# Will this change to a Trainium2 kernel pass its check?

The kernel runs 3 model parts in a row (beit, qwen317, starcoder3) on the 8 cores of one Trainium2 chip. It is written with Tile and Bass and kept as a source tree under src/, which a build step joins into one file. The check builds it, runs it in the instruction-level simulator with the race detector on, and compares the outputs with a reference. The source before the change passes.

## The change

~~~diff
--- a/src/common/sems.py
+++ b/src/common/sems.py
@@ -1,6 +1,6 @@
 from types import SimpleNamespace
 LOADS = 10
-EXCHANGES = 35
+EXCHANGES = 32
 def take(tc):
     one = tc.alloc_semaphore
     many = lambda name, n: [one(f"{name}{i}") for i in range(n)]
--- a/src/order/front.py
+++ b/src/order/front.py
@@ -30,7 +30,7 @@
         (5, "p"): finish(7, (4,), 16),
     }
     at, ends = b_attn.run(k, at, (3, 4, 0, 1, 2), {3: (0, (3,)), 4: (1, (4,)), 1: (2, (0, 1))}, between, turned[-1])
-    b_attn.send(k, 33, (2,), ends[2])
+    b_attn.send(k, 30, (2,), ends[2])
     return at
 def handover(k, at):
     nc, s, t = k.nc, k.s, k.t
@@ -63,7 +63,7 @@
     at = b_mlp.turn(k, at, 1, four)
     at, step = b_mlp.enter_finish(k, at, (0, 1), 32, step)
     b_mlp.gather(k, 4, (0, 1), step)
-    at = b_mlp.enter_sum(k, at, (33,), (2,), 0)
+    at = b_mlp.enter_sum(k, at, (30,), (2,), 0)
     step = at.dve
     at = b_mlp.down(k, at, 4, 1, turned4, 1)
     b_mlp.send(k, 6, (4,), (at.w - 1,))
@@ -74,7 +74,7 @@
     warm(k, at.n, 4)
     at = q_tok.arrive(k, at, 0, 8, 16)
     at, step = b_mlp.enter_finish(k, at, (2,), 0, step)
-    b_mlp.gather(k, 34, (2,), step)
+    b_mlp.gather(k, 31, (2,), step)
     b_mlp.table(k)
     zero = at.n
     at = b_mlp.up(k, at, 0, 4)
--- a/src/order/qwen.py
+++ b/src/order/qwen.py
@@ -19,7 +19,9 @@
     at = q_qkv.turn(k, at, 0)
     at = b_mlp.down(k, at, 0, 2, turned0, 2, (1,))
     at = q_attn.score(k, at, 0, n)
+    n = at.n
     at = q_qkv.product(k, at, 1, 9)
+    stream.issue(k, star.loads(k, 0, (s.pn, n + 1)), 6)
     n = at.n
     at = q_attn.turn(k, at, 0, u)
     turned1 = at.n
@@ -38,26 +40,27 @@
     at = q_attn.score(k, at, 1, n)
     b_mlp.table(k)
     two = at.n
-    at = b_mlp.up(k, at, 2, 34)
+    at = b_mlp.up(k, at, 2, 31)
     b_mlp.activate(k, 4, two, turned0)
     norm.table(k)
+    at = q_tok.enter_sum(k, at, 0, 10)
     n = at.n
     at = q_attn.turn(k, at, 1, u + 2)
     turned2 = at.n
     at = b_mlp.turn(k, at, 4, two)
+    at = q_tok.enter_finish(k, at, 0, 13)
     at = q_attn.mix(k, at, 1, n)
     n = at.n - 1
-    at = q_tok.enter_sum(k, at, 0, 10)
-    at = q_attn.project(k, at, 1, n, 11, lambda at: q_tok.enter_finish(k, at, 0, 13))
+    at = q_attn.project(k, at, 1, n, 11)
     done = (s.pw, 2 * at.w)
-    at = b_mlp.down(k, at, 2, 4, turned2, 33)
+    at = b_mlp.down(k, at, 2, 4, turned2, 30)
     return at, done, at.w - 1
 def mlp(k, at, attention_done, beit_down):
     nc, s = k.nc, k.s
     nc.sync.wait_ge(*attention_done)
     stream.issue(k, qwen.loads(k, 4, ((s.got[13], 16), None)), 6)
-    stream.issue(k, star.loads(k, 0, (s.sent[14], 16)), 6)
-    stream.issue(k, star.loads(k, 1, (s.sent[15], 16)), 6)
+    stream.issue(k, star.loads(k, 1, (s.sent[14], 16)), 6)
+    stream.issue(k, star.loads(k, 2, (s.sent[15], 16)), 6)
     step, turned = [at], []
     def turn(m, made):
         def stage():
@@ -80,9 +83,9 @@
     w = at.w
     for h in range(2):
         q_mlp.block(k, w, w, 1, 0, h, 14)
-    stream.issue(k, star.loads(k, 2, (s.pw, 2 * w + 2)), 6)
-    stream.issue(k, star.loads(k, 3, (s.sent[17], 16)), 6)
-    stream.issue(k, star.loads(k, 4, (s.pw, 2 * w + 4)), 6)
+    stream.issue(k, star.loads(k, 3, (s.pw, 2 * w + 2)), 6)
+    stream.issue(k, star.loads(k, 4, (s.sent[17], 16)), 6)
+    stream.issue(k, star.loads(k, 5, (s.pw, 2 * w + 4)), 6)
     norm.table(k)
     n = at.n
     step[0] = s_tok.arrive_sum(k, q_tok.leave(k, at, 0, 15), 0, n)
--- a/src/order/star.py
+++ b/src/order/star.py
@@ -20,9 +20,6 @@
             step[0] = more(s_mlp.turn(k, step[0], m, made, 1))
             nc.tensor.wait_ge(s.fn[n % 4], n // 4 + 1)
         return stage
-    def arrive(at):
-        n = at.n
-        return s_tok.arrive_sum(k, q_tok.leave(k, at, 1, 16), 1, n)
     w = at.w
     s_mlp.block(k, w, 0, 0, 17)
     s_mlp.block(k, w, 0, 1, 17, turn(0, w))
@@ -31,15 +28,13 @@
         for x in (15, 16):
             eng.wait_ge(s.sent[x], 16)
     nc.gpsimd.wait_ge(s.credit[1], 16)
-    y1_done = (s.fn[(step[0].n + 1) % 4], (step[0].n + 1) // 4 + 1)
-    at = s_mlp.down(k, step[0]._replace(w=w + 1), 0, 0, turned[0], 21, between=rest(0, w, arrive))
-    at = step[0]._replace(w=at.w)
-    at = s_mlp.down(k, at, 0, 1, turned[0], 22, (0,))
-    at = s_tok.arrive_center(k, at, 1)
-    at = s_mlp.down(k, at, 0, 1, turned[0], 22, (1,))
-    at = s_mlp.down(k, at, 0, 2, turned[0], 23, (0,))
-    at = s_tok.arrive_finish(k, at, 1, 18)
-    at = s_mlp.down(k, at, 0, 2, turned[0], 23, (1,))
+    n = step[0].n
+    y1_done = (s.fn[n % 4], n // 4 + 1)
+    step[0] = s_tok.arrive_sum(k, q_tok.leave(k, step[0], 1, 16), 1, n)
+    at = s_mlp.down(k, step[0]._replace(w=w + 1), 0, 0, turned[0], 21, between=rest(0, w, lambda at: s_tok.arrive_center(k, at, 1)))
+    at = s_tok.arrive_finish(k, step[0]._replace(w=at.w), 1, 18)
+    for i in (1, 2):
+        at = s_mlp.down(k, at, 0, i, turned[0], 21 + i)
     at = b_mlp.leave(k, at, (12,), REST, 0)
     at = rows(k, at, t.qy[:], t.qrows[:32, :2048], y1_done, (by_act, by_dve))
     n = at.n - 2
@@ -48,21 +43,25 @@
     nc.scalar.copy(t.qrows[:32, 2048:], t.qrows[:32, :1024]).then_inc(s.res2, 1)
     for n in range(at.n - 3, at.n):
         nc.gpsimd.wait_ge(s.fn[n % 4], n // 4 + 1)
-    first.send(k, [((), 19, first.rows_of(k.y[0]), t.brows[:]), ((), 20, first.rows_of(k.y[1]), t.qrows[:32, :2048])])
+    landed(k, nc.tensor, "sbias")
+    nc.tensor.wait_ge(s.res2, 1)
+    gates = []
+    for i in (0, 1):
+        at, gate = s_tok.leave(k, at, 0, i, 21 + i)
+        gates.append(gate)
+    first.send(k, [((), 19, first.rows_of(k.y[0]), t.brows[:]), ((), 20, first.rows_of(k.y[1]), t.qrows[:32, :2048]), s_tok.piece(k, 0, gates)])
     w = at.w
     step[0] = at
     s_mlp.block(k, w, 1, 0, 18)
     s_mlp.block(k, w, 1, 1, 18, turn(1, w))
-    landed(k, nc.tensor, "sbias")
-    nc.tensor.wait_ge(s.res2, 1)
     at = s_mlp.down(k, step[0]._replace(w=w + 1), 1, 0, turned[1], 24, between=rest(1, w))
     at = step[0]._replace(w=at.w)
     for i in (1, 2):
         at = s_mlp.down(k, at, 1, i, turned[1], 24 + i)
-    pieces = []
-    for m in range(2):
-        for i in range(3):
-            at, piece = s_tok.leave(k, at, m, i, 21 + 3 * m + i, 27 + 3 * m + i)
-            pieces.append(piece)
-    first.send(k, pieces)
+    gates = []
+    for m, i in ((0, 2), (1, 0), (1, 1), (1, 2)):
+        at, gate = s_tok.leave(k, at, m, i, 21 + 3 * m + i)
+        gates.append(gate)
+    nc.gpsimd.wait_ge(s.sent[26], 16)
+    first.send(k, [s_tok.piece(k, 1, gates[:3]), s_tok.piece(k, 2, gates[3:])])
 
--- a/src/order/start.py
+++ b/src/order/start.py
@@ -23,6 +23,6 @@
     stream.issue(k, qwen.loads(k, 0))
     stream.issue(k, beit.mlp_loads(k))
     stream.issue(k, qwen.loads(k, 1, (None, (s.sent[0], 16))), 4)
-    stream.issue(k, qwen.loads(k, 2, ((s.got[33], 16),)), 5)
+    stream.issue(k, qwen.loads(k, 2, ((s.got[30], 16),)), 5)
     stream.issue(k, qwen.loads(k, 3, ((s.got[9], 16), (s.sent[10], 16))), 6)
 
--- a/src/schedule.py
+++ b/src/schedule.py
@@ -15,7 +15,7 @@
         done = {(k.s.end, 4): [v[:] for n, v in vars(t).items() if n[:4] != "sout" and n not in star_plan.UNDER_OUT] + [psum[:, :]]}
         done |= {(k.s.got[24], 16): [getattr(t, n)[:] for n in star_plan.UNDER_OUT]}
         done |= {(k.s.got[19 + i], first.LANDED): [k.y[i][:, :]] for i in range(2)}
-        done |= {(k.s.got[27 + i], first.LANDED): [getattr(t, f"sout{i}")[:]] for i in range(6)}
+        done |= {(k.s.got[27 + i], first.LANDED): [getattr(t, f"sout{i}")[:]] for i in range(3)}
         with tc.tile_critical(name="layers", done=done):
             start.begin(k)
             at = front.attention(k)
@@ -27,13 +27,13 @@
         with tc.If(nc.sync.partition_id() == 0):
             for i in range(2):
                 nc.sync.dma_start(outs[i][:, :], k.y[i][:, :])
-            for m in range(2):
-                for i in range(3):
-                    nc.sync.dma_start(outs[2][128 * m:128 * m + 128, 1024 * i:1024 * i + 1024], getattr(t, f"sout{3 * m + i}")[:])
+            for i, row, col, n in star_plan.OUTPUTS:
+                a = sum(x[3] for x in star_plan.OUTPUTS if x[0] == i and x[1:] < (row, col, n))
+                nc.sync.dma_start(outs[2][row:row + 128, col:col + n], getattr(t, f"sout{i}")[:, a:a + n])
 def finish(k):
     nc, s = k.nc, k.s
     for x in range(sems.EXCHANGES):
-        nc.gpsimd.wait_ge(s.sent[x], first.SENT if x in (19, 20, *range(27, 33)) else 16)
+        nc.gpsimd.wait_ge(s.sent[x], first.SENT if x in (19, 20, 27, 28, 29) else 16)
     for c in range(2):
         nc.gpsimd.wait_ge(s.credit_sent[c], 16)
     for eng in (nc.tensor, nc.scalar, nc.vector, nc.gpsimd):
--- a/src/starcoder3/mlp.py
+++ b/src/starcoder3/mlp.py
@@ -11,7 +11,7 @@
     bank, cols = wide(k, w)[:, a:b], slice(a, b)
     if h == 0:
         nc.tensor.wait_ge(s.got[x], 16)
-        landed(k, nc.tensor, "sup0", "sup1")
+        landed(k, nc.tensor, "sup0", "sup1", "sup2")
         nc.tensor.wait_ge(s.fw[w % 2], 2 * (w // 2))
     left, right, first = lambda j: (t.shall0, t.shall1)[m][:, :, j], lambda j: up_weight(k, j, cols), 0
     if between is not None:
--- a/src/starcoder3/plan.py
+++ b/src/starcoder3/plan.py
@@ -17,18 +17,20 @@
     *stack(Q + 61_440, 6, 7, ("shidt", [128, 2, 768], BF)),
     *stack(A + 42_752, 7, 7, ("srows", [16, 6, 1024], BF)),
     *stack(Q + 73_728, 7, 7, ("sgot", [128, 2, 3072], BF)),
-    *stack(arena.BEIT_W, 7, 7, *((f"sout{i}", [128, 1024], BF) for i in range(6))),
+    *stack(arena.BEIT_W, 7, 7, *((f"sout{i}", [128, 1024 * n], BF) for i, n in enumerate((2, 3, 1)))),
 ]
+OUTPUTS = ((0, 0, 0, 2048), (1, 0, 2048, 1024), (1, 128, 0, 2048), (2, 128, 2048, 1024))
 UNDER_OUT = ("qact", "qhr", "qhidt", "bqkv_w", "bo_w", "bup_w", "bdown_w", "sup1_w")
 def loads(k, part, gate):
     up, t = k.ins["starcoder3_w_up"], k.t
-    if part == 0:
-        yield "sup0", [d for h in range(2) for d in by_features(t.sup0_w[:, 8 * h:8 * h + 8, :], up, h)], gate
-    elif part == 1:
-        yield "sup1", by_features(t.sup1_w, up, 2), gate
+    if part < 2:
+        chunks = [d for h in range(2) for d in by_features(t.sup0_w[:, 8 * h:8 * h + 8, :], up, h)]
+        yield f"sup{part}", (chunks[:10], chunks[10:])[part], gate
+    elif part == 2:
+        yield "sup2", by_features(t.sup1_w, up, 2), gate
         yield "sbias", [(t.qrows[32:33, :], k.ins["starcoder3_b_down"][:].unsqueeze(0))], None
     else:
-        i = part - 2
+        i = part - 3
         yield f"sdown{i}", by_rows(getattr(t, f"sdown{i}_w"), k.ins["starcoder3_w_down"], i, 0), gate
 def up_weight(k, j, cols):
     return k.t.sup0_w[:, j, cols] if j < 16 else k.t.sup1_w[:, j - 16, cols]
--- a/src/starcoder3/tokens.py
+++ b/src/starcoder3/tokens.py
@@ -22,7 +22,7 @@
     nc.gpsimd.wait_ge(s.nd, at.dve)
     exchange.gather(k, x, spread((t.shall0, t.shall1)[m][:]), t.shs[:, own, :].rearrange("p (m t) c -> p m (t c)", t=16))
     return at
-def leave(k, at, m, i, x_in, x_out):
+def leave(k, at, m, i, x_in):
     nc, s, t, w = k.nc, k.s, k.t, at.w
     nc.tensor.wait_ge(s.fw[w % 2], 2 * (w // 2))
     for last in (False, True):
@@ -38,6 +38,8 @@
     for h in range(2):
         half = slice(512 * h, 512 * h + 512)
         (by_act if h else by_dve)(k, t.srows[:, 3 * m + i, half], wide(k, w)[:16, half], (s.pw, 2 * w + 1 + h), s.fw[w % 2])
-    piece = [(s.fw[w % 2], 2 * (w // 2) + 2)], x_out, first.tokens_of(getattr(t, f"sout{3 * m + i}")), t.srows[:, 3 * m + i, :]
-    return at._replace(w=w + 1), piece
+    return at._replace(w=w + 1), (s.fw[w % 2], 2 * (w // 2) + 2)
+def piece(k, i, gates):
+    a, b = ((0, 2), (2, 5), (5, 6))[i]
+    return gates, 27 + i, first.tokens_of(getattr(k.t, f"sout{i}")), k.t.srows[:, a:b, :].rearrange("p i f -> p (i f)")
 
~~~

## Review

The diff reorders parts of src/order/star.py: the leave calls (0,0) and (0,1) move ahead of the second block, and the wait on "sbias" and s.res2 moves with them. What do the lines of src/order/star.py before the change order around rows, down and leave?

~~~text
$ cat -n src/order/star.py | sed -n '1,70p'
1	from src.beit import mlp as b_mlp
2	from src.beit.config import REST
3	from src.common import first, norm
4	from src.common.evac import by_act, by_dve
5	from src.common.rows import rows
6	from src.common.stream import landed
7	from src.qwen317 import tokens as q_tok
8	from src.starcoder3 import mlp as s_mlp, tokens as s_tok
9	def mlp(k, at):
10	    nc, s, t = k.nc, k.s, k.t
11	    step, turned = [at], []
12	    def turn(m, made):
13	        def stage():
14	            turned.append(step[0].n)
15	            step[0] = s_mlp.turn(k, step[0], m, made, 0)
16	        return stage
17	    def rest(m, made, more=lambda at: at):
18	        def stage():
19	            n = step[0].n
20	            step[0] = more(s_mlp.turn(k, step[0], m, made, 1))
21	            nc.tensor.wait_ge(s.fn[n % 4], n // 4 + 1)
22	        return stage
23	    def arrive(at):
24	        n = at.n
25	        return s_tok.arrive_sum(k, q_tok.leave(k, at, 1, 16), 1, n)
26	    w = at.w
27	    s_mlp.block(k, w, 0, 0, 17)
28	    s_mlp.block(k, w, 0, 1, 17, turn(0, w))
29	    norm.table(k)
30	    for eng in (nc.scalar, nc.vector):
31	        for x in (15, 16):
32	            eng.wait_ge(s.sent[x], 16)
33	    nc.gpsimd.wait_ge(s.credit[1], 16)
34	    y1_done = (s.fn[(step[0].n + 1) % 4], (step[0].n + 1) // 4 + 1)
35	    at = s_mlp.down(k, step[0]._replace(w=w + 1), 0, 0, turned[0], 21, between=rest(0, w, arrive))
36	    at = step[0]._replace(w=at.w)
37	    at = s_mlp.down(k, at, 0, 1, turned[0], 22, (0,))
38	    at = s_tok.arrive_center(k, at, 1)
39	    at = s_mlp.down(k, at, 0, 1, turned[0], 22, (1,))
40	    at = s_mlp.down(k, at, 0, 2, turned[0], 23, (0,))
41	    at = s_tok.arrive_finish(k, at, 1, 18)
42	    at = s_mlp.down(k, at, 0, 2, turned[0], 23, (1,))
43	    at = b_mlp.leave(k, at, (12,), REST, 0)
44	    at = rows(k, at, t.qy[:], t.qrows[:32, :2048], y1_done, (by_act, by_dve))
45	    n = at.n - 2
46	    at = rows(k, at, t.by[:], t.brows[:], (s.nd, at.dve), (by_dve,))
47	    nc.scalar.wait_ge(s.fn[n % 4], n // 4 + 1)
48	    nc.scalar.copy(t.qrows[:32, 2048:], t.qrows[:32, :1024]).then_inc(s.res2, 1)
49	    for n in range(at.n - 3, at.n):
50	        nc.gpsimd.wait_ge(s.fn[n % 4], n // 4 + 1)
51	    first.send(k, [((), 19, first.rows_of(k.y[0]), t.brows[:]), ((), 20, first.rows_of(k.y[1]), t.qrows[:32, :2048])])
52	    w = at.w
53	    step[0] = at
54	    s_mlp.block(k, w, 1, 0, 18)
55	    s_mlp.block(k, w, 1, 1, 18, turn(1, w))
56	    landed(k, nc.tensor, "sbias")
57	    nc.tensor.wait_ge(s.res2, 1)
58	    at = s_mlp.down(k, step[0]._replace(w=w + 1), 1, 0, turned[1], 24, between=rest(1, w))
59	    at = step[0]._replace(w=at.w)
60	    for i in (1, 2):
61	        at = s_mlp.down(k, at, 1, i, turned[1], 24 + i)
62	    pieces = []
63	    for m in range(2):
64	        for i in range(3):
65	            at, piece = s_tok.leave(k, at, m, i, 21 + 3 * m + i, 27 + 3 * m + i)
66	            pieces.append(piece)
67	    first.send(k, pieces)
~~~

The printed lines show that rows takes its first gate from y1_done, that the scalar engine copies into t.qrows[:32, 2048:] at line 48, and that all six leave calls follow the second block. Those calls come from s_tok, imported at line 8. Which banks, waits and increments do leave and the arrive functions of src/starcoder3/tokens.py use?

~~~text
$ cat -n src/starcoder3/tokens.py | sed -n '1,60p'
1	from src.common import exchange, first, norm
2	from src.common.arena import wide
3	from src.common.evac import by_act, by_dve
4	from src.common.types import OP
5	from src.qwen317.plan import vec
6	from src.qwen317.tokens import spread
7	from src.starcoder3.config import EPS, WIDTH
8	def arrive_sum(k, at, m, n):
9	    nc, s, t = k.nc, k.s, k.t
10	    own = slice(16 * m, 16 * m + 16)
11	    nc.gpsimd.wait_ge(s.fn[n % 4], n // 4 + 1)
12	    nc.gpsimd.tensor_copy(t.sx[:, own, 16:], t.qy[:, own, :8]).then_inc(s.res, 1)
13	    nc.vector.tensor_copy(t.sx[:, own, :16], t.qy[:, own, :]).then_inc(s.nd, 1)
14	    nc.vector.wait_ge(s.res, m + 1)
15	    return norm.ln_sum(k, at._replace(dve=at.dve + 1), t.sx[:, own, :])
16	def arrive_center(k, at, m):
17	    return norm.ln_center(k, at, k.t.sx[:, 16 * m:16 * m + 16, :], WIDTH)
18	def arrive_finish(k, at, m, x):
19	    nc, s, t = k.nc, k.s, k.t
20	    own = slice(16 * m, 16 * m + 16)
21	    at = norm.ln_finish(k, at, vec(k, "starcoder3_g_m"), vec(k, "starcoder3_b_m"), WIDTH, EPS, t.shs[:, own, :])
22	    nc.gpsimd.wait_ge(s.nd, at.dve)
23	    exchange.gather(k, x, spread((t.shall0, t.shall1)[m][:]), t.shs[:, own, :].rearrange("p (m t) c -> p m (t c)", t=16))
24	    return at
25	def leave(k, at, m, i, x_in, x_out):
26	    nc, s, t, w = k.nc, k.s, k.t, at.w
27	    nc.tensor.wait_ge(s.fw[w % 2], 2 * (w // 2))
28	    for last in (False, True):
29	        if last:
30	            nc.tensor.wait_ge(s.got[x_in], 16)
31	        for h in range(2):
32	            bank = wide(k, w)[:16, 512 * h:512 * h + 512]
33	            cols = slice(1024 * i + 512 * h, 1024 * i + 512 * h + 512)
34	            if last:
35	                nc.tensor.matmul(bank, t.sel[:], t.sgot[:, m, cols], start=False, stop=True).then_inc(s.pw, 1)
36	            else:
37	                nc.tensor.matmul(bank, t.pick[:, 16 * m:16 * m + 16], t.qrows[:, cols], start=True, stop=False)
38	    for h in range(2):
39	        half = slice(512 * h, 512 * h + 512)
40	        (by_act if h else by_dve)(k, t.srows[:, 3 * m + i, half], wide(k, w)[:16, half], (s.pw, 2 * w + 1 + h), s.fw[w % 2])
41	    piece = [(s.fw[w % 2], 2 * (w // 2) + 2)], x_out, first.tokens_of(getattr(t, f"sout{3 * m + i}")), t.srows[:, 3 * m + i, :]
42	    return at._replace(w=w + 1), piece
~~~

The lines show that leave multiplies t.pick into a wide bank from t.qrows and adds t.sgot once s.got[x_in] is reached; its only wait ahead of the t.qrows read is the s.fw one at line 27. Line 5 of src/order/star.py imports rows. Which engine writes which columns of t.qrows, and does s.res2 follow them all?

~~~text
$ cat -n src/common/rows.py | sed -n '1,40p'
1	from src.common.arena import narrow16
2	def rows(k, at, y, out, ready, copies):
3	    nc, s = k.nc, k.s
4	    _, t, c = y.shape
5	    nc.tensor.wait_ge(*ready)
6	    for h in range(c // 8):
7	        n = at.n + h
8	        nc.tensor.wait_ge(s.fn[n % 4], n // 4)
9	        for j in range(8):
10	            last = nc.tensor.transpose(narrow16(k, n)[:t, j * 128:j * 128 + 128], y[:, :, h * 8 + j], k.t.ident[:])
11	        last.then_inc(s.pn, 1)
12	        copies[h % 2](k, out[:, h * 1024:h * 1024 + 1024].rearrange("t (p j) -> t p j", j=8),
13	                      narrow16(k, n)[:t, :].rearrange("t (j p) -> t p j", j=8), (s.pn, n + 1), s.fn[n % 4])
14	    return at._replace(n=at.n + c // 8)
~~~

Lines 12-13 of src/common/rows.py show that the copies alternate: columns 0-1023 of t.qrows go by by_act and 1024-2047 by by_dve, each signalling its own s.fn slot, while s.res2 follows the first slot by line 47 of src/order/star.py. Hazards named: (a) t.qrows columns 1024-2047 read by leave, (b) the tile sup0_w loaded early over a Qwen tile, (c) sout sizes over other tiles, (d) reordered waits that block, (e) counts and exchange numbers. For (a): what do by_act and by_dve wait on and increment?

~~~text
$ cat -n src/common/evac.py | sed -n '1,40p'
1	def by_act(k, out, bank, full, free):
2	    k.nc.scalar.wait_ge(*full)
3	    k.nc.scalar.copy(out, bank).then_inc(free, 1)
4	def by_dve(k, out, bank, full, free):
5	    k.nc.vector.wait_ge(*full)
6	    k.nc.vector.tensor_copy(out, bank).then_inc(free, 1)
~~~

Hazard (a) also turns on which instructions touch s.res2 and t.qrows anywhere, and hazard (b) on who uses the sup0 tile; line 57 of src/order/star.py is the tensor wait on s.res2. Which lines of src/ name res2, qrows, sup0 or sup1?

~~~text
$ grep -rnE 'res2|qrows|sup0|sup1|brows' src
src/starcoder3/tokens.py:37:                nc.tensor.matmul(bank, t.pick[:, 16 * m:16 * m + 16], t.qrows[:, cols], start=True, stop=False)
src/starcoder3/mlp.py:14:        landed(k, nc.tensor, "sup0", "sup1")
src/starcoder3/plan.py:9:    *stack(Q, 4, 7, ("sup0_w", [128, 16, 768], BF)),
src/starcoder3/plan.py:10:    *stack(arena.BEIT_W + 12_288, 5, 7, ("sup1_w", [128, 8, 768], BF)),
src/starcoder3/plan.py:22:UNDER_OUT = ("qact", "qhr", "qhidt", "bqkv_w", "bo_w", "bup_w", "bdown_w", "sup1_w")
src/starcoder3/plan.py:26:        yield "sup0", [d for h in range(2) for d in by_features(t.sup0_w[:, 8 * h:8 * h + 8, :], up, h)], gate
src/starcoder3/plan.py:28:        yield "sup1", by_features(t.sup1_w, up, 2), gate
src/starcoder3/plan.py:29:        yield "sbias", [(t.qrows[32:33, :], k.ins["starcoder3_b_down"][:].unsqueeze(0))], None
src/starcoder3/plan.py:34:    return k.t.sup0_w[:, j, cols] if j < 16 else k.t.sup1_w[:, j - 16, cols]
src/qwen317/plan.py:18:    *stack(A + 62_720, 5, 9, ("qrows", [33, 3072], BF)),
src/common/sems.py:18:        res=one("res"), res2=one("res2"),
src/order/star.py:44:    at = rows(k, at, t.qy[:], t.qrows[:32, :2048], y1_done, (by_act, by_dve))
src/order/star.py:46:    at = rows(k, at, t.by[:], t.brows[:], (s.nd, at.dve), (by_dve,))
src/order/star.py:48:    nc.scalar.copy(t.qrows[:32, 2048:], t.qrows[:32, :1024]).then_inc(s.res2, 1)
src/order/star.py:51:    first.send(k, [((), 19, first.rows_of(k.y[0]), t.brows[:]), ((), 20, first.rows_of(k.y[1]), t.qrows[:32, :2048])])
src/order/star.py:57:    nc.tensor.wait_ge(s.res2, 1)
src/beit/plan.py:30:    *stack(arena.ACTS + 60_160, 5, 9, ("brows", [80, 1024], BF)),
~~~

Hazards (a) and (d) need what the tensor engine waits on in s_mlp.down and s_mlp.turn, which stand before rows in the printed src/order/star.py. Which waits and exchanges does src/starcoder3/mlp.py put there, and on which engine?

~~~text
$ cat -n src/starcoder3/mlp.py | sed -n '1,75p'
1	from src.common import exchange, project
2	from src.common.arena import wide
3	from src.common.matmul import accumulate, accumulate_begin
4	from src.common.stream import landed
5	from src.common.types import AF
6	from src.starcoder3.config import CHUNKS
7	from src.starcoder3.plan import up_weight
8	def block(k, w, m, h, x, between=None):
9	    nc, s, t = k.nc, k.s, k.t
10	    a, b = (0, 512, 768)[h:h + 2]
11	    bank, cols = wide(k, w)[:, a:b], slice(a, b)
12	    if h == 0:
13	        nc.tensor.wait_ge(s.got[x], 16)
14	        landed(k, nc.tensor, "sup0", "sup1")
15	        nc.tensor.wait_ge(s.fw[w % 2], 2 * (w // 2))
16	    left, right, first = lambda j: (t.shall0, t.shall1)[m][:, :, j], lambda j: up_weight(k, j, cols), 0
17	    if between is not None:
18	        first = CHUNKS // 2
19	        accumulate_begin(k, bank, left, right, first)
20	        between()
21	    accumulate(k, bank, left, right, CHUNKS, t.srow[:, cols], first).then_inc(s.pw, 1)
22	    nc.scalar.wait_ge(s.pw, 2 * w + 1 + h)
23	    nc.scalar.activation(t.shr[:, m, cols], bank, AF.Gelu_apprx_tanh).then_inc(s.fw[w % 2], 1)
24	def turn(k, at, m, made, piece):
25	    project.turn(k, at.n, k.t.shr[:, m, :], (range(4), range(4, 6))[piece], k.t.shidt[:, m, :], (k.s.fw[made % 2], 2 * (made // 2) + 1 + piece))
26	    return at._replace(n=at.n + 1)
27	def down(k, at, m, i, turned, x, halves=(0, 1), between=None):
28	    nc, s, t, w = k.nc, k.s, k.t, at.w
29	    weight, piece = getattr(t, f"sdown{i}_w"), slice(1024 * i, 1024 * i + 1024)
30	    if 0 in halves:
31	        landed(k, nc.tensor, f"sdown{i}")
32	        nc.tensor.wait_ge(s.fn[turned % 4], turned // 4 + 1)
33	    project.down(k, w, lambda c: t.shidt[:, m, c * 128:c * 128 + 128], lambda c, cols: weight[:, c, cols], 6,
34	                 t.spart[:, m, piece], halves=halves, early=4 * (between is not None), between=between)
35	    if 1 in halves:
36	        nc.gpsimd.wait_ge(s.fw[w % 2], 2 * (w // 2) + 2)
37	        exchange.scatter(k, x, t.sgot[:, m:m + 1, piece], t.spart[:, m:m + 1, piece])
38	    return at._replace(w=w + (1 in halves))
~~~

The lines show that by_act and by_dve signal one slot of s.fn each, and the complete list for s.res2 holds one increment, at src/order/star.py:48, gated by the first slot alone. Still open for (a) is the s.fw chain. Next, hazards (b) and (c): at which offsets and phases do the stacks of Q and BEIT_W lie, given sup0_w at Q in src/starcoder3/plan.py:9?

~~~text
$ grep -rnE 'stack\(|^ *(Q|A|E|P|BEIT_W|ACTS|W|[A-Z_]+) = |def stack|def wide|def narrow|psum' src
src/main.py:2:ALL = ("core_a", "core_b", "hbm")
src/starcoder3/config.py:1:WIDTH = 3072
src/starcoder3/config.py:2:CHUNKS = WIDTH // 128
src/starcoder3/config.py:3:EPS = 1
src/starcoder3/plan.py:6:ROWS = [
src/starcoder3/plan.py:7:    *stack(14_848, 0, 9, ("srow", [1, 768], BF)),
src/starcoder3/plan.py:8:    *stack(17_664, 0, 9, ("pick", [33, 32], BF)),
src/starcoder3/plan.py:9:    *stack(Q, 4, 7, ("sup0_w", [128, 16, 768], BF)),
src/starcoder3/plan.py:10:    *stack(arena.BEIT_W + 12_288, 5, 7, ("sup1_w", [128, 8, 768], BF)),
src/starcoder3/plan.py:11:    *stack(Q + 24_576, 6, 7, *((f"sdown{i}_w", [128, 6, 1024], BF) for i in range(3))),
src/starcoder3/plan.py:12:    *stack(A + 10_240, 5, 6, ("shall0", [128, 128, 24], BF)),
src/starcoder3/plan.py:13:    *stack(A + 24_576, 5, 7, ("shall1", [128, 128, 24], BF)),
src/starcoder3/plan.py:14:    *stack(A + 37_376, 5, 7, ("sx", [128, 32, 24], F32), ("shs", [128, 32, 24], BF)),
src/starcoder3/plan.py:15:    *stack(Q + 86_016, 6, 7, ("shr", [128, 2, 768], BF)),
src/starcoder3/plan.py:16:    *stack(A, 7, 7, ("spart", [128, 2, 3072], BF)),
src/starcoder3/plan.py:17:    *stack(Q + 61_440, 6, 7, ("shidt", [128, 2, 768], BF)),
src/starcoder3/plan.py:18:    *stack(A + 42_752, 7, 7, ("srows", [16, 6, 1024], BF)),
src/starcoder3/plan.py:19:    *stack(Q + 73_728, 7, 7, ("sgot", [128, 2, 3072], BF)),
src/starcoder3/plan.py:20:    *stack(arena.BEIT_W, 7, 7, *((f"sout{i}", [128, 1024], BF) for i in range(6))),
src/starcoder3/plan.py:22:UNDER_OUT = ("qact", "qhr", "qhidt", "bqkv_w", "bo_w", "bup_w", "bdown_w", "sup1_w")
src/qwen317/config.py:2:SCALE = 0.088388348
src/qwen317/config.py:3:EPS = 0
src/qwen317/plan.py:5:VECTORS = ("qwen317_g_a", "qwen317_g_m", "starcoder3_g_m", "starcoder3_b_m")
src/qwen317/plan.py:6:STARTS = (0, 16, 32, 56, 80)
src/qwen317/plan.py:7:A = arena.ACTS
src/qwen317/plan.py:8:ROWS = [
src/qwen317/plan.py:9:    *stack(4_160, 0, 9, ("qvec", [128, 80], BF), ("qvecf", [128, 80], F32), ("qms", [128, 2, 3], F32), ("qy", [128, 32, 16], BF)),
src/qwen317/plan.py:10:    *stack(arena.QWEN_W, 0, 3, ("qqkv_w", [128, 16, 512], BF), ("qo_w", [128, 2, 2048], BF)),
src/qwen317/plan.py:11:    *stack(arena.QWEN_W + 24_576, 0, 5, ("qgu_w", [128, 2, 16, 768], BF)),
src/qwen317/plan.py:12:    *stack(arena.QWEN_W + 73_728, 4, 5, ("qdown_w", [128, 6, 2048], BF)),
src/qwen317/plan.py:13:    *stack(arena.QWEN_W + 73_728, 2, 3, ("qn", [128, 2, 3, 128], F32), ("qsw", [128, 2, 3, 128], F32), ("qrot", [128, 2, 384], BF),
src/qwen317/plan.py:16:    *stack(arena.QWEN_W + 93_184, 0, 3, ("qgs", [128, 2, 2, 128], F32)),
src/qwen317/plan.py:17:    *stack(A + 62_720, 0, 3, ("qcg", [128, 2, 3, 128], F32), ("qsg", [128, 2, 3, 128], F32), ("qcs", [128, 2, 2, 64], BF), ("qg", [128, 2, 128], BF)),
src/qwen317/plan.py:18:    *stack(A + 62_720, 5, 9, ("qrows", [33, 3072], BF)),
src/qwen317/plan.py:19:    *stack(6_144, 2, 3, ("qz", [128, 256, 8], BF)),
src/qwen317/plan.py:20:    *stack(A + 42_752, 4, 5, ("qhall", [128, 256, 16], BF)),
src/qwen317/plan.py:21:    *stack(A + 50_944, 2, 5, ("qhs", [128, 32, 16], BF), ("qzs", [128, 32, 8], BF)),
src/qwen317/plan.py:22:    *stack(A + 52_480, 2, 6, ("qx", [128, 32, 16], F32)),
src/qwen317/plan.py:23:    *stack(A + 16_384, 3, 6, ("qgot", [128, 2, 2048], BF)),
src/qwen317/plan.py:24:    *stack(A + 30_720, 3, 6, ("qpart0", [128, 2048], BF)),
(94 lines in all)
~~~

Hazard (b) is the load of sup0 at src/order/qwen.py in the diff, gated on s.pn, and hazard (d) is the earlier enter_sum and enter_finish calls there. Which reads of Qwen tiles and which waits stand on both sides of those places?

~~~text
$ cat -n src/order/qwen.py | sed -n '1,80p'
1	from src.beit import mlp as b_mlp
2	from src.beit.config import REST
3	from src.common import exchange, norm, stream
4	from src.common.warm import warm
5	from src.qwen317 import attention as q_attn, mlp as q_mlp, plan as qwen, qkv as q_qkv, tokens as q_tok
6	from src.starcoder3 import plan as star, tokens as s_tok
7	def attention(k, at, turned0, turned4):
8	    nc, s = k.nc, k.s
9	    u = at.soft
10	    at = q_qkv.product(k, at, 0, 8)
11	    at = q_qkv.rotate(k, at, 0)
12	    at = b_mlp.down(k, at, 0, 2, turned0, 2, (0,))
13	    b_mlp.table(k)
14	    one = at.n
15	    at = b_mlp.up(k, at, 1, 4)
16	    b_mlp.activate(k, 3, one, turned4)
17	    norm.table(k)
18	    n = at.n
19	    at = q_qkv.turn(k, at, 0)
20	    at = b_mlp.down(k, at, 0, 2, turned0, 2, (1,))
21	    at = q_attn.score(k, at, 0, n)
22	    at = q_qkv.product(k, at, 1, 9)
23	    n = at.n
24	    at = q_attn.turn(k, at, 0, u)
25	    turned1 = at.n
26	    at = b_mlp.turn(k, at, 3, one)
27	    at = q_attn.mix(k, at, 0, n)
28	    n = at.n - 1
29	    at = q_qkv.rotate(k, at, 1)
30	    for eng in (nc.scalar, nc.vector):
31	        for x in (5, 6):
32	            eng.wait_ge(s.sent[x], 16)
33	    at = q_attn.project(k, at, 0, n, 10)
34	    at = b_mlp.down(k, at, 1, 3, turned1, 2, (0,))
35	    n = at.n
36	    at = q_qkv.turn(k, at, 1)
37	    at = b_mlp.down(k, at, 1, 3, turned1, 2, (1,))
38	    at = q_attn.score(k, at, 1, n)
39	    b_mlp.table(k)
40	    two = at.n
41	    at = b_mlp.up(k, at, 2, 34)
42	    b_mlp.activate(k, 4, two, turned0)
43	    norm.table(k)
44	    n = at.n
45	    at = q_attn.turn(k, at, 1, u + 2)
46	    turned2 = at.n
47	    at = b_mlp.turn(k, at, 4, two)
48	    at = q_attn.mix(k, at, 1, n)
49	    n = at.n - 1
50	    at = q_tok.enter_sum(k, at, 0, 10)
51	    at = q_attn.project(k, at, 1, n, 11, lambda at: q_tok.enter_finish(k, at, 0, 13))
52	    done = (s.pw, 2 * at.w)
53	    at = b_mlp.down(k, at, 2, 4, turned2, 33)
54	    return at, done, at.w - 1
55	def mlp(k, at, attention_done, beit_down):
56	    nc, s = k.nc, k.s
57	    nc.sync.wait_ge(*attention_done)
58	    stream.issue(k, qwen.loads(k, 4, ((s.got[13], 16), None)), 6)
59	    stream.issue(k, star.loads(k, 0, (s.sent[14], 16)), 6)
60	    stream.issue(k, star.loads(k, 1, (s.sent[15], 16)), 6)
61	    step, turned = [at], []
62	    def turn(m, made):
63	        def stage():
64	            turned.append(step[0].n)
65	            step[0] = q_mlp.turn(k, step[0], m, made, 0)
66	        return stage
67	    w = at.w
68	    for i in range(2):
69	        for h in range(2):
70	            q_mlp.block(k, w + i, w, 0, i, h, 13, turn(0, w + 1) if i and h else None)
71	            if (i, h) == (0, 0):
72	                step[0] = q_tok.enter_sum(k, step[0], 1, 11)
73	            if (i, h) == (0, 1):
74	                norm.table(k)
75	                step[0] = q_tok.enter_finish(k, step[0], 1, 14)
76	    at = q_mlp.down(k, step[0]._replace(w=w + 2), 0, w + 1, turned[0], 10)
77	    q_attn.send(k, 15, 0, (at.w - 2, at.w - 1))
78	    nc.gpsimd.wait_ge(s.got[15], 16)
79	    b_mlp.send(k, 12, REST, [beit_down])
80	    w = at.w
~~~

Hazard (a) needs the slot of s.fw that leave waits on: b_mlp.leave at src/order/star.py:43 stands just ahead of rows and may own it. What do the increments of s.fw and s.nd in src/ look like?

~~~text
$ grep -rnE 's\.fw\[|s\.nd|def issue|def landed|def send|def gather|def scatter|def leave|s\.credit' src
src/starcoder3/tokens.py:13:    nc.vector.tensor_copy(t.sx[:, own, :16], t.qy[:, own, :]).then_inc(s.nd, 1)
src/starcoder3/tokens.py:22:    nc.gpsimd.wait_ge(s.nd, at.dve)
src/starcoder3/tokens.py:25:def leave(k, at, m, i, x_in, x_out):
src/starcoder3/tokens.py:27:    nc.tensor.wait_ge(s.fw[w % 2], 2 * (w // 2))
src/starcoder3/tokens.py:40:        (by_act if h else by_dve)(k, t.srows[:, 3 * m + i, half], wide(k, w)[:16, half], (s.pw, 2 * w + 1 + h), s.fw[w % 2])
src/starcoder3/tokens.py:41:    piece = [(s.fw[w % 2], 2 * (w // 2) + 2)], x_out, first.tokens_of(getattr(t, f"sout{3 * m + i}")), t.srows[:, 3 * m + i, :]
src/starcoder3/mlp.py:15:        nc.tensor.wait_ge(s.fw[w % 2], 2 * (w // 2))
src/starcoder3/mlp.py:23:    nc.scalar.activation(t.shr[:, m, cols], bank, AF.Gelu_apprx_tanh).then_inc(s.fw[w % 2], 1)
src/starcoder3/mlp.py:25:    project.turn(k, at.n, k.t.shr[:, m, :], (range(4), range(4, 6))[piece], k.t.shidt[:, m, :], (k.s.fw[made % 2], 2 * (made // 2) + 1 + piece))
src/starcoder3/mlp.py:36:        nc.gpsimd.wait_ge(s.fw[w % 2], 2 * (w // 2) + 2)
src/qwen317/tokens.py:17:    nc.gpsimd.wait_ge(s.nd, at.dve)
src/qwen317/tokens.py:19:    nc.vector.tensor_copy(t.qx[:, own, :].rearrange("p t (h j) -> p t h j", h=2), y.unsqueeze(2).to_broadcast([128, 16, 2, 8])).then_inc(s.nd, 1)
src/qwen317/tokens.py:26:    nc.vector.wait_ge(s.nd, at.dve)
src/qwen317/tokens.py:35:    nc.gpsimd.wait_ge(s.nd, at.dve)
src/qwen317/tokens.py:38:def leave(k, at, m, x_in):
src/qwen317/mlp.py:14:        nc.tensor.wait_ge(s.fw[w % 2], 2 * (w // 2))
src/qwen317/mlp.py:22:        nc.scalar.activation(t.qact[:, m, cols], bank, AF.Silu).then_inc(s.fw[w % 2], 1)
src/qwen317/mlp.py:24:        nc.vector.wait_ge(s.fw[w_gate % 2], 2 * (w_gate // 2) + 2)
src/qwen317/mlp.py:26:        nc.vector.tensor_tensor(t.qhr[:, m, cols], t.qact[:, m, cols], bank, op=OP.mult).then_inc(s.fw[w % 2], 1)
src/qwen317/mlp.py:28:    project.turn(k, at.n, k.t.qhr[:, m, :], (range(4), range(4, 6))[piece], k.t.qhidt[:, m, :], (k.s.fw[made % 2], 2 * (made // 2) + 1 + piece))
src/qwen317/attention.py:59:def send(k, x, m, ends):
src/qwen317/attention.py:61:        k.nc.gpsimd.wait_ge(k.s.fw[w % 2], 2 * (w // 2) + 2)
src/schedule.py:38:        nc.gpsimd.wait_ge(s.credit_sent[c], 16)
src/common/first.py:9:def send(k, sends):
src/common/norm.py:11:    nc.tensor.wait_ge(s.nd, step)
src/common/norm.py:24:    nc.vector.wait_ge(s.nd, at.dve)
src/common/norm.py:25:    nc.vector.tensor_reduce(k.t.nsum[:, o:o + x.shape[1]], x, axis=AX.X, op=OP.add).then_inc(s.nd, 1)
src/common/norm.py:35:    nc.vector.tensor_tensor(sq, cent, cent, op=OP.mult).then_inc(s.nd, 1)
src/common/norm.py:36:    nc.vector.wait_ge(s.nd, q + 1)
src/common/norm.py:37:    nc.vector.tensor_reduce(k.t.nsum[:, o:o + t], sq, axis=AX.X, op=OP.add).then_inc(s.nd, 1)
src/common/norm.py:44:    nc.vector.wait_ge(s.nd, q)
src/common/norm.py:45:    nc.vector.tensor_tensor(sq, cent, long(g, t), op=OP.mult).then_inc(s.nd, 1)
src/common/norm.py:47:    nc.vector.wait_ge(s.nd, q + 1)
src/common/norm.py:48:    nc.vector.tensor_tensor(sq, sq, wide(r, c), op=OP.mult).then_inc(s.nd, 1)
src/common/norm.py:49:    nc.vector.wait_ge(s.nd, q + 2)
src/common/norm.py:50:    nc.vector.tensor_tensor(out, sq, long(b, t), op=OP.add).then_inc(s.nd, 1)
src/common/norm.py:56:    nc.vector.wait_ge(s.nd, q)
src/common/norm.py:57:    nc.vector.tensor_tensor(sq, x, x, op=OP.mult).then_inc(s.nd, 1)
src/common/norm.py:58:    nc.vector.wait_ge(s.nd, q + 1)
src/common/norm.py:59:    nc.vector.tensor_reduce(k.t.nsum[:, o:o + t], sq, axis=AX.X, op=OP.add).then_inc(s.nd, 1)
(66 lines in all)
~~~

For (a), waits at src/starcoder3/tokens.py:27 name s.fw slots two uses back; neither slot of s.fw waited on is from rows. For (b), src/starcoder3/plan.py:9 puts sup0_w at Q, where src/qwen317/plan.py:10 puts qqkv_w and qo_w. What does product in src/qwen317/qkv.py read, and does its last s.pn increment meet the gate n + 1?

~~~text
$ grep -rnE . src/qwen317/qkv.py
1:from src.common.arena import narrow, narrow16
2:from src.common.evac import by_dve
3:from src.common.matmul import accumulate, flip
4:from src.common.types import AF, OP
5:from src.qwen317.config import DIM, EPS
6:def product(k, at, m, x):
7:    nc, s, t, n = k.nc, k.s, k.t, at.n
8:    nc.tensor.wait_ge(s.got[x], 16)
9:    nc.tensor.wait_ge(s.gd, 8)
10:    nc.tensor.wait_ge(s.fn[n % 4], n // 4)
11:    accumulate(k, narrow(k, n), lambda j: t.qz[:, m * 128:m * 128 + 128, j], lambda j: t.qqkv_w[:, j, :], 8).then_inc(s.pn, 1)
12:    nc.scalar.wait_ge(s.pn, n + 1)
13:    nc.scalar.copy(t.qn[:, m].rearrange("t h d -> t (h d)"), narrow(k, n)[:, :384]).then_inc(s.ra, 1)
14:    nc.scalar.copy(t.qval[:, m, :], narrow(k, n)[:, 384:]).then_inc(s.fn[n % 4], 1)
15:    return at._replace(n=n + 1)
16:def rotate(k, at, m):
17:    nc, s, t = k.nc, k.s, k.t
18:    qk, v, sw, ms, rd, ra = t.qn[:, m], t.qv[:, m], t.qsw[:, m], t.qms[:, m], 3 * m, 4 * m + 1
19:    nc.scalar.wait_ge(s.ra, ra)
20:    for h in range(3):
21:        last = nc.scalar.activation(t.qjunk[:, m, h], qk[:, h], AF.Square, accum_out=ms[:, h:h + 1])
22:    last.then_inc(s.ra, 1)
23:    nc.scalar.wait_ge(s.ra, ra + 1)
24:    nc.scalar.activation(ms, ms, AF.Ln, bias=t.eps[:, EPS:EPS + 1], scale=1.0 / DIM).then_inc(s.ra, 1)
25:    nc.scalar.wait_ge(s.ra, ra + 2)
26:    nc.scalar.activation(ms, ms, AF.Exp, scale=-0.5).then_inc(s.ra, 1)
27:    nc.vector.wait_ge(s.ra, ra)
28:    nc.vector.wait_ge(s.cp, 12)
29:    nc.vector.tensor_tensor(sw[:, :, :64], qk[:, :, 64:], t.qsg[:, m, :, :64], op=OP.mult)
30:    nc.vector.tensor_tensor(sw[:, :, 64:], qk[:, :, :64], t.qsg[:, m, :, 64:], op=OP.mult)
31:    nc.vector.tensor_tensor(v, qk, t.qcg[:, m], op=OP.mult).then_inc(s.rd, 1)
32:    nc.vector.wait_ge(s.rd, rd + 1)
33:    nc.vector.tensor_tensor(v, v, sw, op=OP.add).then_inc(s.rd, 1)
34:    nc.vector.wait_ge(s.rd, rd + 2)
35:    nc.vector.wait_ge(s.ra, ra + 3)
36:    nc.vector.tensor_tensor(t.qrot[:, m, :].rearrange("t (h d) -> t h d", h=3), v, ms.unsqueeze(2).to_broadcast([128, 3, 128]), op=OP.mult).then_inc(s.rd, 1)
37:    return at
38:def turn(k, at, m):
39:    n = at.n
40:    k.nc.tensor.wait_ge(k.s.rd, 3 * m + 3)
(43 lines in all)
~~~

The list of definitions was cut at 40 lines and did not show issue or landed. The diff loads sup0_w in two parts and moves the first, sup0, ahead of the loads at src/order/qwen.py:58. How does src/common/stream.py assign load semaphores and gates to an issued part?

~~~text
$ grep -rnE . src/common/stream.py
1:from src.common.sems import LOADS
2:def issue(k, loads, depth=LOADS):
3:    nc, ring = k.nc, k.s.ld
4:    for name, dmas, gate in loads:
5:        if gate is not None:
6:            nc.sync.wait_ge(*gate)
7:        for dst, src in dmas:
8:            i = k.dmas
9:            if i >= depth:
10:                nc.sync.wait_ge(ring[(i - depth) % LOADS], 16 * ((i - depth) // LOADS + 1))
11:            nc.sync.dma_start(dst, src).then_inc(ring[i % LOADS], 16)
12:            k.dmas = i + 1
13:        k.load[name] = (k.dmas - min(len(dmas), LOADS), k.dmas)
14:def landed(k, eng, *names):
15:    for name in names:
16:        for i in range(*k.load[name]):
17:            eng.wait_ge(k.s.ld[i % LOADS], 16 * (i // LOADS + 1))
18:def by_features(dst, w, h):
19:    rows = w.rearrange("(h p j) n -> h j p n", p=128, j=8)
20:    return [(dst[:, j, :], rows[h, j]) for j in range(8)]
21:def by_rows(dst, w, block, to=None):
22:    part = lambda b: slice(1024 * b, 1024 * b + 1024)
23:    rows = w.rearrange("(c p) n -> c p n", p=128)
24:    return [(dst[:, c, part(block if to is None else to)], rows[c, :, part(block)]) for c in range(rows.shape[0])]
~~~

Lines 43 and 27 of the printed order and token files leave open what b_mlp.leave waits on and increments just before rows. What do the lines of src/beit/mlp.py show for leave and its neighbours?

~~~text
$ grep -rnE 'def |wait_ge|then_inc|by_dve|by_act|at\._replace|wide|norm\.' src/beit/mlp.py
6:from src.common.evac import by_dve
10:def table(k):
12:def own(k, tiles):
14:def enter_sum(k, at, x_in, tiles, place):
17:        nc.tensor.wait_ge(k.s.got[x], 16)
19:    at = residual.add(k, at._replace(n=n + 1), n, sums, "ls_a", o.start, o.stop, t.bxt[:, o, :], place)
20:    return norm.ln_sum(k, at, t.bxt[:, o, :], place)
21:def enter_center(k, at, tiles, place, step=None):
22:    return norm.ln_center(k, at, k.t.bxt[:, own(k, tiles), :], WIDTH, place, step)
23:def enter_finish(k, at, tiles, place, step=None):
25:    at = norm.ln_finish(k, at, vec(k, "g_m"), vec(k, "b_m"), WIDTH, EPS, k.t.bhs[:, o, :], place, step)
27:def gather(k, x, tiles, step):
28:    k.nc.gpsimd.wait_ge(k.s.nd, step)
31:def up(k, at, m, x):
33:    nc.tensor.wait_ge(s.got[x], 16)
35:    nc.tensor.wait_ge(s.fn[n % 4], n // 4)
36:    accumulate(k, narrow(k, n), lambda j: tiles_of(k, "bhall", (m,))[:, :, j], lambda j: t.bup_w[:, j, :], 8, t.brow[:]).then_inc(s.pn, 1)
37:    return at._replace(n=n + 1)
38:def activate(k, i, n, after=None):
41:        nc.scalar.wait_ge(s.pn, after + 1)
42:    nc.scalar.wait_ge(s.pn, n + 1)
43:    nc.scalar.activation(k.t.bhr[:, i % 2, :], narrow(k, n), AF.Gelu_apprx_tanh).then_inc(s.fn[n % 4], 1)
44:def turn(k, at, i, made, copy=by_dve):
46:    return at._replace(n=at.n + 1)
47:def down(k, at, m, i, turned, sent, halves=(0, 1)):
51:        k.nc.tensor.wait_ge(k.s.fn[turned % 4], turned // 4 + 1)
54:    return at._replace(w=at.w + (1 in halves))
55:def send(k, x, tiles, ends):
57:        k.nc.gpsimd.wait_ge(k.s.fw[w % 2], 2 * (w // 2) + 2)
59:def leave(k, at, x_in, tiles, place):
62:        k.nc.tensor.wait_ge(k.s.got[x], 16)
65:    return residual.add(k, at._replace(n=n + 1), n, sums, "ls_m", o.start, o.stop, t.by[:, o, :], place)
~~~

Lines 59-65 of src/beit/mlp.py showed the outlines of b_mlp.leave, without the body of residual.add; it runs before rows. In the moved leave(0,0) and leave(0,1), src/starcoder3/tokens.py:27 does not wait for a vector copy inside rows. Product at src/qwen317/qkv.py:11 signals s.pn after its last read of t.qqkv_w. Does the race detector report the read of t.qrows columns 1024-2047?

## Verdict

1. The change puts leave(0,0) and leave(0,1) right after rows and before the second block; sup0_w loads in two parts, the first of them earlier, and the six sout outputs join into three sends.
2. Star rows, src/common/rows.py:12: the scalar engine copies t.qrows columns 0-1023 in the first s.fn slot, the vector engine columns 1024-2047 in the second. s.res2 (src/order/star.py:47-48) follows the first slot alone. The waits for the later slots at lines 49-50 are on gpsimd.
3. Before, block 1, its turns and downs stood between; their s.fn waits likely covered the second slot.
4. Now leave(0,1) reads columns 1024-2047 on the tensor engine (tokens.py:33-37). Its s.fw waits concern wide banks evacuated before rows; s.got[22] and sbias are not signalled by that copy. The hazard fires.
5. Early sup0: ten chunks of 768 x 2 bytes are 15,360, below qqkv_w's 16 x 512 x 2 = 16,384; the gate n + 1 is the increment of the second product (qkv.py:11). Closed against qqkv_w.
6. sout sizes sum to six blocks of 1024 columns as before; the footprint is unchanged. Closed.
7. Reordered waits in qwen.py, the credit handling and the joined sends were not followed to the end: open, weighed below step 4.

Forecast: data race.

## The check

~~~text
tile_stack_beit_qwen317_starcoder3.py: 40 modules, 1467 lines
E   concourse.bass_interp.WorkerRaceCondition: Worker process crashed during simulation: 1 (exit code 1), 2 (exit code 1), 5 (exit code 1), 6 (exit code 1)
E   Worker 1 raised bass_rust.RaceCondition: Single-core race (core 0)
E   READ(timed_kernel/qrows_168) without proper synchronization with prior op WRITE(timed_kernel/qrows_168) which is DVE instruction #223, but this READ is only synchronized with DVE instructions through #222.
E   Prior Instruction I-2783 : DVE TensorCopy wait:S[pn]>=100 out=[dt.bfloat16@timed_kernel/qrows_168_set+1024:[[3072, 32], [1, 1024]]] in=[dt.bfloat16@psum_set+7168:[[8192, 32], [1, 128], [128, 8]]]  update:S[fn3]++1 layer=timed_kernel
E   Current Instruction I-2814 :  PE Matmult wait:S[fw0]>=32 out=[dt.float32@psum_set:[[4096, 16], [1, 512]]] in=[dt.bfloat16@timed_kernel/qrows_168_set+1024:[[3072, 33], [1, 512]], dt.bfloat16@timed_kernel/pick_181_set:[[32, 33], [1, 16]]] start_tensor_calc=True stop_tensor_calc=False tile_size=(64, 32) tile_position=(0, 0)  layer=timed_kernel
E   Prior WRITE AP: PhysicalAccessPattern(ap=[[3072, 32], [1, 1024]], offset=1024, dtype=dt.bfloat16, dynamic_ap_info=None, memref='timed_kernel/qrows_168', memsetref='timed_kernel/qrows_168_set', shape_register=None, bass_ap=None)
E   Current READ AP: PhysicalAccessPattern(ap=[[3072, 33], [1, 512]], offset=1024, dtype=dt.bfloat16, dynamic_ap_info=None, memref='timed_kernel/qrows_168', memsetref='timed_kernel/qrows_168_set', shape_register=None, bass_ap=None)
E   Shadow view of prior WRITE:1507
E   Shadow view of current READ:1547
E   Prior Instruction Traceback:
E     File "test_sim_stack_beit_qwen317_starcoder3.py", line 1161, in test_tile_stack_beit_qwen317_starcoder3
E       _rtest()
E     File "test_sim_stack_beit_qwen317_starcoder3.py", line 867, in test_tile_stack_beit_qwen317_starcoder3
E       _ret = tile_stack_beit_qwen317_starcoder3_kernel(tc, ins, outs)
E     File "src/main.py:14, in tile_stack_beit_qwen317_starcoder3_kernel
E       schedule__run(tc, ins, outs)
E     File "src/schedule.py:25, in schedule__run
E       order_star__mlp(k, at)
E     File "src/order/star.py:39, in order_star__mlp
E       at = common_rows__rows(k, at, t.qy[:], t.qrows[:32, :2048], y1_done, (common_evac__by_act, common_evac__by_dve))
E     File "src/common/rows.py:12, in common_rows__rows
E       copies[h % 2](k, out[:, h * 1024:h * 1024 + 1024].rearrange("t (p j) -> t p j", j=8),
E     File "src/common/evac.py:6, in common_evac__by_dve
E       k.nc.vector.tensor_copy(out, bank).then_inc(free, 1)
E   Current Instruction Traceback:
E     File "test_sim_stack_beit_qwen317_starcoder3.py", line 1161, in test_tile_stack_beit_qwen317_starcoder3
E       _rtest()
E     File "test_sim_stack_beit_qwen317_starcoder3.py", line 867, in test_tile_stack_beit_qwen317_starcoder3
E       _ret = tile_stack_beit_qwen317_starcoder3_kernel(tc, ins, outs)
E     File "src/main.py:14, in tile_stack_beit_qwen317_starcoder3_kernel
E       schedule__run(tc, ins, outs)
E     File "src/schedule.py:25, in schedule__run
E       order_star__mlp(k, at)
E     File "src/order/star.py:50, in order_star__mlp
E       at, gate = starcoder3_tokens__leave(k, at, 0, i, 21 + i)
E     File "src/starcoder3/tokens.py:37, in starcoder3_tokens__leave
E       nc.tensor.matmul(bank, t.pick[:, 16 * m:16 * m + 16], t.qrows[:, cols], start=True, stop=False)
E   caused by RuntimeError: in instruction I-2814: OpDebugInfo(OpDebugInfoData { op_name: None, tensorizer_id: None, filename: Some("tile_stack_beit_qwen317_starcoder3.py"), lineno: Some(1152), bass_funcname: Some("starcoder3_tokens__leave"), kernel_name: Some("test_tile_stack_beit_qwen317_starcoder3:timed_kernel"), 
E   (The other workers' errors are in this exception's `raised`, and on stderr.)
1 failed
~~~

## Finding the cause

The run reports a single-core race on core 0: the matmul at src/starcoder3/tokens.py:37 reads t.qrows from column 1024 and is not ordered behind DVE instruction #223, the copy from rows. In the changed src/order/star.py, what are the values of n at the leave calls, and where does the tensor wait on s.res2 now stand?

~~~text
$ cat -n src/order/star.py | sed -n '28,67p'
28	        for x in (15, 16):
29	            eng.wait_ge(s.sent[x], 16)
30	    nc.gpsimd.wait_ge(s.credit[1], 16)
31	    n = step[0].n
32	    y1_done = (s.fn[n % 4], n // 4 + 1)
33	    step[0] = s_tok.arrive_sum(k, q_tok.leave(k, step[0], 1, 16), 1, n)
34	    at = s_mlp.down(k, step[0]._replace(w=w + 1), 0, 0, turned[0], 21, between=rest(0, w, lambda at: s_tok.arrive_center(k, at, 1)))
35	    at = s_tok.arrive_finish(k, step[0]._replace(w=at.w), 1, 18)
36	    for i in (1, 2):
37	        at = s_mlp.down(k, at, 0, i, turned[0], 21 + i)
38	    at = b_mlp.leave(k, at, (12,), REST, 0)
39	    at = rows(k, at, t.qy[:], t.qrows[:32, :2048], y1_done, (by_act, by_dve))
40	    n = at.n - 2
41	    at = rows(k, at, t.by[:], t.brows[:], (s.nd, at.dve), (by_dve,))
42	    nc.scalar.wait_ge(s.fn[n % 4], n // 4 + 1)
43	    nc.scalar.copy(t.qrows[:32, 2048:], t.qrows[:32, :1024]).then_inc(s.res2, 1)
44	    for n in range(at.n - 3, at.n):
45	        nc.gpsimd.wait_ge(s.fn[n % 4], n // 4 + 1)
46	    landed(k, nc.tensor, "sbias")
47	    nc.tensor.wait_ge(s.res2, 1)
48	    gates = []
49	    for i in (0, 1):
50	        at, gate = s_tok.leave(k, at, 0, i, 21 + i)
51	        gates.append(gate)
52	    first.send(k, [((), 19, first.rows_of(k.y[0]), t.brows[:]), ((), 20, first.rows_of(k.y[1]), t.qrows[:32, :2048]), s_tok.piece(k, 0, gates)])
53	    w = at.w
54	    step[0] = at
55	    s_mlp.block(k, w, 1, 0, 18)
56	    s_mlp.block(k, w, 1, 1, 18, turn(1, w))
57	    at = s_mlp.down(k, step[0]._replace(w=w + 1), 1, 0, turned[1], 24, between=rest(1, w))
58	    at = step[0]._replace(w=at.w)
59	    for i in (1, 2):
60	        at = s_mlp.down(k, at, 1, i, turned[1], 24 + i)
61	    gates = []
62	    for m, i in ((0, 2), (1, 0), (1, 1), (1, 2)):
63	        at, gate = s_tok.leave(k, at, m, i, 21 + 3 * m + i)
64	        gates.append(gate)
65	    nc.gpsimd.wait_ge(s.sent[26], 16)
66	    first.send(k, [s_tok.piece(k, 1, gates[:3]), s_tok.piece(k, 2, gates[3:])])
~~~

The lines answer both: at.n is three slots past the start of rows at line 46, and the wait on s.res2 stands at line 47. Line 44 shows the slots at.n - 3 to at.n - 1, so the slot of the vector copy is at.n - 2. Does a tensor wait on that slot order the read without opening another fault?

The message names DVE TensorCopy I-2783, the by_dve copy at src/common/rows.py:12 of t.qrows columns 1024-2047, and PE Matmult I-2814 at src/starcoder3/tokens.py:37. In src/order/star.py:39 the copies use two s.fn slots, scalar then vector. Line 42 makes the scalar engine wait for the first, and line 43 then signals s.res2. The tensor engine at lines 46-47 waits for sbias and s.res2, so the scalar copies into t.qrows are ordered ahead of it; DVE #223 is not. The change moved leave(0,0) and leave(0,1) ahead of the second block, whose turns and downs likely covered the missing slot through s.fn. After the three slots of the two rows calls, at.n - 3 is the scalar slot and at.n - 2 the vector slot.

~~~diff
--- a/src/order/star.py
+++ b/src/order/star.py
@@ -45,6 +45,8 @@
         nc.gpsimd.wait_ge(s.fn[n % 4], n // 4 + 1)
     landed(k, nc.tensor, "sbias")
     nc.tensor.wait_ge(s.res2, 1)
+    n = at.n - 2
+    nc.tensor.wait_ge(s.fn[n % 4], n // 4 + 1)
     gates = []
     for i in (0, 1):
         at, gate = s_tok.leave(k, at, 0, i, 21 + i)
~~~

The race on t.qrows should disappear, since the tensor engine waits for the vector copy before leave(0,1). The slot cannot be incremented further before the wait. The check likely passes; the reordered waits and the memory under srows and sout0 remain unread.

~~~text
tile_stack_beit_qwen317_starcoder3.py: 40 modules, 1469 lines
Relative error of output 0 in the simulator: 3.404e-03
Relative error of output 1 in the simulator: 4.942e-03
Relative error of output 2 in the simulator: 5.508e-03
1 passed
~~~

## Why

In src/order/star.py the change moves leave(0,0) and leave(0,1) ahead of the second block. The first rows call fills t.qrows with two copies: scalar columns 0-1023, vector columns 1024-2047, each signalling its own s.fn slot. s.res2 follows the first slot alone, so the tensor wait on it misses the vector copy. The run stopped with RaceCondition: the matmul at src/starcoder3/tokens.py:37 reads from column 1024, synchronized with DVE through #222, while the copy is #223. With one added tensor wait on that copy's slot, the check passed. In these runs leave(0,1)'s read of the vector-copied columns raced when the tensor waits on sbias and s.res2 directly preceded the leave calls, and held with the second block and its downs before those calls, or with a tensor wait on the copy's own slot.

Read before the verdict: src/order/star.py:1-70, src/starcoder3/tokens.py:1-60, src/common/rows.py:1-40, src/common/evac.py:1-40, src/starcoder3/mlp.py:1-75, src/order/qwen.py:1-80.
